# Will this change to a Trainium2 kernel pass its check?

The kernel runs 3 model parts in a row (nomic, lumina, bloom560) on the 8 cores of one Trainium2 chip. It is written with Tile and Bass and kept as a source tree under src/, which a build step joins into one file. The check builds it, runs it in the instruction-level simulator with the race detector on, and compares the outputs with a reference. The source before the change passes.

## The change

~~~diff
--- a/src/common/attention.py
+++ b/src/common/attention.py
@@ -26,7 +26,7 @@
         self.neg = None if self.single else arena.tile(tag + "_neg", [P, 2, nk // chunk, 4], F32)
         self.low = arena.tile(tag + "_low", [P, 2, 4], BF)
         self.maxima, self.ready, self.twinned = {}, {}, {}
-        self.twins_free = None
+        self.twins_free = {}
         self.free = {}
         self.n_score = self.n_st = 0
         self.stored = {}
@@ -61,7 +61,7 @@
         half = self.chunk // 2
         q, k = (x[64:128, :] for x in b.twin)
         src = b.k[0:64, :].rearrange("p (c h n) -> p c h n", h=2, n=half)[:, :, 1]
-        self.pipe.wait("vector", self.twins_free)
+        self.pipe.wait("vector", self.twins_free.get(id(b.q)) or self.twins_free.get(None))
         self.nc.vector.tensor_copy(q, b.q[0:64, :])
         last = self.nc.vector.tensor_copy(k.rearrange("p (c n) -> p c n", n=half), src)
         self.twinned[id(b.twin)] = self.pipe.mark("vector", last)
@@ -96,7 +96,7 @@
     def step(self, i, b, t, tiles):
         nc, pipe, (slot, done) = self.nc, self.pipe, self.waiting.pop(0)
         mix, prob = self.mix[i % 2], self.prob[i % 2]
-        pipe.wait("scalar", done, self.free.get(("prob", i % 2)) if t == 0 else None)
+        pipe.wait("scalar", done, self.free.get(("prob", i % 2)) if t == 0 else None, self.free.pop(("prob", i % 2, t), None))
         made = pipe.mark("scalar", nc.scalar.activation(prob[t][:, : b.w], self.st[slot][:, : b.w], ACT.Exp, scale=self.scale))
         self.free["st", slot] = made
         def add():
@@ -138,6 +138,7 @@
             if blocks[i].twin and all(b.twin is not blocks[i].twin for b in blocks[1:i]):
                 plan.insert(max(0, len(plan) - len(units) - 2), (plan[max(0, len(plan) - len(units) - 2)][0], lambda b=blocks[i]: self.make_twin(b)))
         def take(g):
+            nonlocal plan
             while plan and plan[0][0] <= g:
                 plan.pop(0)[1]()
         self.rows(0, blocks[0])
@@ -148,7 +149,7 @@
         for step in steps[:2]:
             self.scores_t(*step)
         if late:
-            late()
+            plan = sorted(plan + late(), key=lambda entry: entry[0])
         take(-1)
         for g, (i, b, t) in enumerate(steps):
             add = self.step(i, b, t, tiles)
--- a/src/lumina/qkv.py
+++ b/src/lumina/qkv.py
@@ -112,14 +112,18 @@
         for unit, warm in zip(maxima[2:], (2, 5)):
             unit()
             att.keep_warm(warm)
+        att.twins_free[id(self.q[2])] = self.marks["v", TOKENS // P - 2]
         def late():
             self.apply(n - 1)
+            att.free["mix", 0] = att.free["inv", 0] = att.free["inv", 1] = self.marks["normed", n - 1]
             self.rotate(n - 1)
+            for t in (3, 5, 7):
+                att.free["prob", 0, t] = self.marks["turned", n - 1]
+            att.free["prob", 1] = self.marks["turned", n - 1]
+            return [(2, place)]
+        def place():
             self.place(n - 1, True)
-            for i in range(2):
-                att.free["prob", i], att.free["inv", i] = self.marks["turned", n - 1], self.marks["normed", n - 1]
-            att.free["mix", 0], att.free["mix", 1] = self.marks["normed", n - 1], self.marks["home1", n - 1]
-            att.twins_free = self.marks["home1", n - 1]
+            att.free["mix", 1] = att.twins_free[None] = self.marks["home1", n - 1]
         return late
     def tiles(self):
         return (
~~~

## Review

The change splits the late norm and placement work in src/lumina/qkv.py and spreads its marks over new keys in att.free and att.twins_free. This read is to show how src/common/attention.py sets up its tiles, marks and twins before the change.

~~~text
$ cat -n src/common/attention.py | sed -n '1,80p'
1	from typing import Any, Callable, NamedTuple
2	from src.common.kinds import ACT, ALU, AX, BF, EXP_SET, F32, P
3	class Block(NamedTuple):
4	    q: Any
5	    k: Any
6	    v: Callable
7	    q0: int
8	    w: int
9	    top: bool
10	    store: Callable
11	    home: Any = None
12	    twin: Any = None
13	def halves(top):
14	    low, high = slice(0, 64), slice(64, 128)
15	    return (low, high) if top else (high, low)
16	class Attention:
17	    def __init__(self, arena, pipe, consts, tag, nk, chunk, scale, prob1=None):
18	        self.nc, self.pipe, self.consts, self.nk, self.chunk, self.scale = arena.nc, pipe, consts, nk, chunk, scale
19	        self.score = [arena.bank(f"score{i}", [P, 1024]) for i in range(2)]
20	        self.st = [arena.bank(f"st{i}", [P, 512]) for i in range(2)]
21	        self.mix = [arena.bank(f"mix{i}", [P, 512]) for i in range(2)]
22	        self.probs = [arena.tile(f"{tag}_prob{i}", [P, nk // P, 512], BF) for i in range(1 if prob1 else 2)]
23	        self.prob = [[tile[:, t, :] for t in range(nk // P)] for tile in self.probs] + ([prob1] if prob1 else [])
24	        self.inv = [arena.tile(f"{tag}_inv{i}", [P, 512], F32) for i in range(2)]
25	        self.single = nk == chunk
26	        self.neg = None if self.single else arena.tile(tag + "_neg", [P, 2, nk // chunk, 4], F32)
27	        self.low = arena.tile(tag + "_low", [P, 2, 4], BF)
28	        self.maxima, self.ready, self.twinned = {}, {}, {}
29	        self.twins_free = None
30	        self.free = {}
31	        self.n_score = self.n_st = 0
32	        self.stored = {}
33	    def tiles(self):
34	        all3 = ("tensor", "vector", "scalar")
35	        out = [(t, all3) for t in self.score] + [(t, ("tensor", "vector", "scalar")) for t in self.probs]
36	        out += [(t, all3) for t in self.st]
37	        out += [(t, all3) for t in self.mix] + [(t, ("vector", "scalar")) for t in self.inv]
38	        out += [] if self.single else [(self.neg, ("vector",))]
39	        return out + [(self.low, ("tensor", "vector")), (self.consts.low, ("tensor",))]
40	    def score_units(self, i, b):
41	        def unit(t, c):
42	            slot = self.n_score % 2
43	            self.n_score += 1
44	            ps = self.score[slot]
45	            self.pipe.wait("tensor", self.free.get(("score", slot)))
46	            rows, half = slice(b.q0 + t * P, b.q0 + (t + 1) * P), self.chunk // 2
47	            both = ps[:].rearrange("p (h n) -> p h n", h=2)[:, :, :half]
48	            split = b.twin and i > 0
49	            if split:
50	                self.pipe.wait("tensor", self.twinned[id(b.twin)])
51	            for h in range(2):
52	                part, k0 = slice(64 * h, 64 * h + 64) if split else slice(0, P), c * self.chunk + h * half
53	                q, k = (b.twin[0], b.twin[1][part, c * half : (c + 1) * half]) if split and h else (b.q, b.k[part, k0 : k0 + half])
54	                last = self.nc.tensor.matmul(both[:, h], q[part, rows], k, start=True, stop=True)
55	            self.pipe.wait("vector", self.pipe.mark("tensor", last), self.free.get(("low", i % 2)) if self.single else None)
56	            out = self.low[:, i % 2, t : t + 1] if self.single else self.neg[:, i % 2, c, t : t + 1]
57	            best = self.nc.vector.reduce_max(out, both, AX.XY, negate=True)
58	            self.free["score", slot] = self.maxima[i] = self.pipe.mark("vector", best)
59	        return [lambda t=t, c=c: unit(t, c) for c in range(self.nk // self.chunk) for t in range(b.w // P)]
60	    def make_twin(self, b):
61	        half = self.chunk // 2
62	        q, k = (x[64:128, :] for x in b.twin)
63	        src = b.k[0:64, :].rearrange("p (c h n) -> p c h n", h=2, n=half)[:, :, 1]
64	        self.pipe.wait("vector", self.twins_free)
65	        self.nc.vector.tensor_copy(q, b.q[0:64, :])
66	        last = self.nc.vector.tensor_copy(k.rearrange("p (c n) -> p c n", n=half), src)
67	        self.twinned[id(b.twin)] = self.pipe.mark("vector", last)
68	    def rows(self, i, b):
69	        nc, pipe, n, slot = self.nc, self.pipe, b.w // P, self.n_score % 2
70	        self.n_score, self.turned_at, ps = self.n_score + 1, slot, self.score[slot]
71	        low, made = self.low[:, i % 2, :n], self.maxima[i]
72	        if not self.single:
73	            neg = self.neg[:, i % 2]
74	            pipe.wait("vector", made, self.free.get(("low", i % 2)))
75	            made = pipe.mark("vector", nc.vector.tensor_tensor(low, neg[:, 0, :n], neg[:, 1, :n], ALU.min))
76	        pipe.wait("tensor", made, self.free.get(("score", slot)))
77	        for t in range(n):
78	            last = nc.tensor.matmul(ps[64:65, t * P : (t + 1) * P], low[:, t : t + 1], self.consts.ident, start=True, stop=True)
79	        self.turned = self.free["low", i % 2] = pipe.mark("tensor", last)
80	    def copy_rows(self, i, b):
~~~

This read is to show step, the plan list, take and the point where late is called, with the readers of att.free.

~~~text
$ cat -n src/common/attention.py | sed -n '80,159p'
80	    def copy_rows(self, i, b):
81	        nc, pipe = self.nc, self.pipe
82	        engine, copy = ("vector", nc.vector.tensor_copy) if self.single and i else ("scalar", nc.scalar.copy)
83	        pipe.wait(engine, self.turned)
84	        made = pipe.mark(engine, copy(b.q[64:65, b.q0 : b.q0 + b.w], self.score[self.turned_at][64:65, : b.w]))
85	        self.ready[i] = self.free["score", self.turned_at] = made
86	    def next_st(self):
87	        slot = self.n_st % 2
88	        self.n_st += 1
89	        self.pipe.wait("tensor", self.free.get(("st", slot)))
90	        return slot, self.st[slot]
91	    def scores_t(self, i, b, t):
92	        slot, ps = self.next_st()
93	        self.pipe.wait("tensor", self.ready[i])
94	        one = self.nc.tensor.matmul(ps[:, : b.w], b.k[:, t * P : (t + 1) * P], b.q[:, b.q0 : b.q0 + b.w], start=True, stop=True)
95	        self.waiting.append((slot, self.pipe.mark("tensor", one)))
96	    def step(self, i, b, t, tiles):
97	        nc, pipe, (slot, done) = self.nc, self.pipe, self.waiting.pop(0)
98	        mix, prob = self.mix[i % 2], self.prob[i % 2]
99	        pipe.wait("scalar", done, self.free.get(("prob", i % 2)) if t == 0 else None)
100	        made = pipe.mark("scalar", nc.scalar.activation(prob[t][:, : b.w], self.st[slot][:, : b.w], ACT.Exp, scale=self.scale))
101	        self.free["st", slot] = made
102	        def add():
103	            pipe.wait("tensor", made, self.free.get(("mix", i % 2)) if t == 0 else None)
104	            last = nc.tensor.matmul(mix[:, : b.w], b.v(t), prob[t][:, : b.w], start=t == 0, stop=t == tiles - 1)
105	            if t == tiles - 1:
106	                self.free["prob", i % 2] = pipe.mark("tensor", last)
107	        return add
108	    def end(self, i, b, part):
109	        nc, pipe, (good, sums) = self.nc, self.pipe, halves(b.top)
110	        mix, inv = self.mix[i % 2], self.inv[i % 2]
111	        if part == 0:
112	            pipe.wait("scalar", self.free["prob", i % 2], self.free.get(("inv", i % 2)))
113	            self.inverted = pipe.mark("scalar", nc.scalar.activation(inv[good, : b.w], mix[sums, : b.w], ACT.Ln))
114	        elif part == 1:
115	            pipe.wait("scalar", self.inverted)
116	            self.inverted = pipe.mark("scalar", nc.scalar.activation(inv[good, : b.w], inv[good, : b.w], ACT.Exp, scale=-1.0))
117	        else:
118	            pipe.wait("vector", self.inverted)
119	            last = pipe.mark("vector", b.store(nc.vector, mix[good, : b.w], inv[good, : b.w]))
120	            self.free["mix", i % 2] = self.free["inv", i % 2] = last
121	            self.stored[id(b.home)] = (b.home, last)
122	    def begin(self, warm=0):
123	        self.nc.scalar.preload_act_table_set(EXP_SET)
124	        self.keep_warm(warm)
125	    def keep_warm(self, n):
126	        self.pipe.wait("tensor", self.free.get(("mix", 1)))
127	        for _ in range(n):
128	            self.nc.tensor.matmul(self.mix[1][:], self.consts.ident, self.consts.low[:].rearrange("p m n -> p (m n)"), start=True, stop=True)
129	    def run(self, blocks, late=None):
130	        tiles, self.waiting = self.nk // P, []
131	        early, lead = (5, 2) if self.single else (4, 3)
132	        turn_at = lambda i: tiles - early if i else tiles - 3
133	        plan = []
134	        for i in range(1, len(blocks)):
135	            units, last = self.score_units(i, blocks[i]), turn_at(i - 1) - lead
136	            first = tiles if i > 1 else last + 3
137	            plan += [(tiles * (i - 1) + last - (len(units) - 1 - n) * first // len(units), unit) for n, unit in enumerate(units)]
138	            if blocks[i].twin and all(b.twin is not blocks[i].twin for b in blocks[1:i]):
139	                plan.insert(max(0, len(plan) - len(units) - 2), (plan[max(0, len(plan) - len(units) - 2)][0], lambda b=blocks[i]: self.make_twin(b)))
140	        def take(g):
141	            while plan and plan[0][0] <= g:
142	                plan.pop(0)[1]()
143	        self.rows(0, blocks[0])
144	        take(-2)
145	        self.keep_warm(2 if late else 0)
146	        self.copy_rows(0, blocks[0])
147	        steps = [(i, b, t) for i, b in enumerate(blocks) for t in range(tiles)]
148	        for step in steps[:2]:
149	            self.scores_t(*step)
150	        if late:
151	            late()
152	        take(-1)
153	        for g, (i, b, t) in enumerate(steps):
154	            add = self.step(i, b, t, tiles)
155	            if t == turn_at(i) + 1 and i + 1 < len(blocks):
156	                self.copy_rows(i + 1, blocks[i + 1])
157	            if i and t in (0, 2, 3):
158	                self.end(i - 1, blocks[i - 1], (0, 2, 3).index(t))
159	            if t in (1, 3):
~~~

This read is to show what apply, rotate and place in src/lumina/qkv.py write, which tiles they use and which marks they leave.

~~~text
$ cat -n src/lumina/qkv.py | sed -n '1,80p'
1	from src.common import project
2	from src.common.kinds import ACT, ALU, BF, P
3	from src.lumina.config import BLOCK, COLS, HALF_CHUNKS, HEADS, TOKENS
4	from src.lumina.fold import V
5	TILES = ((2, "qk"), (1, "k"), (0, "q"))
6	class Heads:
7	    def __init__(self, nc, arena, consts):
8	        self.nc, self.consts = nc, consts
9	        self.v = arena.tile("l_v", [P, TOKENS // P, HEADS, 128], BF)
10	        for h in range(HEADS):
11	            nc.gpsimd.memset(self.v[:, :, h, 0:64] if h == 1 else self.v[:, :, h, 64:128], 1.0)
12	        self.q, self.k = ([arena.tile(f"l_{key}{h}", [P, TOKENS], BF) for h in range(HEADS)] for key in "qk")
13	        for tile in self.q + self.k:
14	            nc.gpsimd.memset(tile[64:128, :], 0.0)
15	        for tile in self.k:
16	            nc.gpsimd.memset(tile[64:65, :], 1.0)
17	        self.eps = arena.eps[1e-6]
18	        self.homes = {"k": self.k[0:2], "q": self.q[0:2], "qk": (self.q[2], self.k[2])}
19	        self.units = [(at, gain, b) for at, gain in TILES for b in range(2)]
20	        self.marks = {}
21	    def take(self, x, fold, tables):
22	        self.x, self.wf, self.bias, self.bv = x, fold.out, fold.bias, fold.bv
23	        self.tables, self.mats, self.turns = tables.base.tables, tables.mats, tables.tile
24	    def at(self, what, u):
25	        return self.marks.get((what, u))
26	    def project(self, u):
27	        at, _, b = self.units[u]
28	        self.pipe.wait("tensor", self.at("normed", u - 3))
29	        out = self.ps[u % 3].rearrange("p (r n) -> p r n", n=BLOCK)
30	        for c in range(HALF_CHUNKS):
31	            last = self.nc.tensor.matmul(out, self.wf[:, c, 128 * at : 128 * at + 128], self.x[:, 4 * b : 4 * b + 4, c, :],
32	                                         start=c == 0, stop=c == HALF_CHUNKS - 1)
33	        self.pipe.wait("scalar", self.pipe.mark("tensor", last), self.at("ms", u - 2))
34	        one = self.nc.scalar.activation(self.sq[u % 2], self.ps[u % 3], ACT.Square, bias=self.bias[:, at : at + 1])
35	        self.marks["sq", u] = self.pipe.mark("scalar", one)
36	    def values(self, t0):
37	        nc, pipe, v = self.nc, self.pipe, self.v
38	        pipe.wait("tensor", self.at("v", t0 - 2))
39	        for t in range(2):
40	            pairs = [(self.x[:, t0 + t, c, :], self.wf[:, c, V]) for c in range(HALF_CHUNKS)]
41	            last = project.accumulate(nc, self.pv[:, t, :], pairs + [(self.consts.ones_b[0:1, :], self.bv[0:1, :])])
42	        pipe.wait("scalar", pipe.mark("tensor", last))
43	        parts = self.pv.rearrange("p t (h e) -> p t h e", e=64)
44	        nc.scalar.copy(v[:, t0 : t0 + 2, 0:3:2, 0:64], parts[:, :, 0:3:2, :])
45	        self.marks["v", t0] = pipe.mark("scalar", nc.scalar.copy(v[:, t0 : t0 + 2, 1, 64:128], parts[:, :, 1, :]))
46	    def norm(self, u):
47	        nc, pipe, i = self.nc, self.pipe, u % 2
48	        pipe.wait("tensor", self.marks["sq", u], self.at("ln", u - 2))
49	        self.marks["ms", u] = pipe.mark("tensor", nc.tensor.matmul(self.ms[i], self.consts.head_mean, self.sq[i], start=True, stop=True))
50	        pipe.wait("scalar", self.marks["ms", u], self.at("normed", u - 2))
51	        self.marks["ln", u] = pipe.mark("scalar", nc.scalar.activation(self.rms[i], self.ms[i], ACT.Ln, bias=self.eps))
52	        pipe.wait("scalar", self.marks["ln", u])
53	        self.marks["rms", u] = pipe.mark("scalar", nc.scalar.activation(self.rms[i], self.rms[i], ACT.Exp, scale=-0.5))
54	    def apply(self, u):
55	        nc, pipe, i = self.nc, self.pipe, u % 2
56	        pipe.wait("vector", self.marks["rms", u])
57	        at = self.units[u][0]
58	        one = nc.vector.scalar_tensor_tensor(self.nrm[i], self.ps[u % 3], self.bias[:, at : at + 1], self.rms[i], ALU.add, ALU.mult)
59	        self.marks["normed", u] = pipe.mark("vector", one)
60	    def rotate(self, u):
61	        nc, pipe, i = self.nc, self.pipe, u % 2
62	        _, gain, b = self.units[u]
63	        span = slice(512 * b, 512 * b + 512)
64	        pipe.wait("vector", self.marks["normed", u], self.at("turned", u - 2))
65	        for to, table in zip((self.a[i], self.b[i]), self.tables):
66	            one = nc.vector.tensor_tensor(to, self.nrm[i], table[:, span], ALU.mult)
67	        free = [self.at("home0", u - 2), self.at("home1", u - 2)] if u < len(self.units) - 1 else self.marks["v", TOKENS // P - 2]
68	        pipe.wait("tensor", pipe.mark("vector", one), free)
69	        nc.tensor.matmul(self.turn[u], self.mats[gain][0], self.a[i], start=True, stop=False)
70	        one = nc.tensor.matmul(self.turn[u], self.mats[gain][1], self.b[i], start=False, stop=True)
71	        self.marks["turned", u] = pipe.mark("tensor", one)
72	    def place(self, u, alone=False):
73	        nc, pipe = self.nc, self.pipe
74	        _, gain, b = self.units[u]
75	        span = slice(512 * b, 512 * b + 512)
76	        both = ("scalar", nc.scalar.copy), ("scalar", nc.scalar.copy) if alone else ("vector", nc.vector.tensor_copy)
77	        for h, (engine, copy) in enumerate(both):
78	            pipe.wait(engine, self.marks["turned", u])
79	            one = copy(self.homes[gain][h][0:64, span], self.turn[u][64 * h : 64 * h + 64])
80	            self.marks[f"home{h}", u] = pipe.mark(engine, one)
~~~

This read is to show the old late function and the code that follows it, including the tiles method.

~~~text
$ cat -n src/lumina/qkv.py | sed -n '80,159p'
80	            self.marks[f"home{h}", u] = pipe.mark(engine, one)
81	    def run(self, att, maxima):
82	        n, self.pipe = len(self.units), att.pipe
83	        self.sq, self.nrm, self.a, self.b = (att.prob[0][2 * i : 2 * i + 2] for i in range(4))
84	        self.rms = [tile[:] for tile in att.inv]
85	        self.ms = [att.score[0][:, 512 * i : 512 * i + 512] for i in range(2)]
86	        self.turn = [att.st[u % 2][:] for u in range(n - 1)] + [att.mix[1][:]]
87	        self.ps = [att.score[1][:, 0:512], att.score[1][:, 512:1024], att.mix[0][:]]
88	        self.pv = att.mix[1][:, : 2 * COLS].rearrange("p (t n) -> p t n", t=2)
89	        att.n_score = 1
90	        for s in range(n):
91	            if s >= 3:
92	                self.place(s - 3)
93	            if s >= 1:
94	                self.norm(s - 1)
95	            self.project(s)
96	            if s >= 2:
97	                self.rotate(s - 2)
98	                self.values(2 * (s - 2))
99	            if s >= 1:
100	                self.apply(s - 1)
101	        self.rotate(n - 2)
102	        att.free["score", 1] = self.marks["normed", n - 2]
103	        maxima[0]()
104	        self.norm(n - 1)
105	        att.free["score", 0], att.free["mix", 1] = self.marks["ln", n - 1], self.marks["v", TOKENS // P - 2]
106	        att.keep_warm(3)
107	        maxima[1]()
108	        att.keep_warm(1)
109	        for u in (n - 3, n - 2):
110	            self.place(u, True)
111	            att.free["st", u % 2] = self.marks["home1", u]
112	        for unit, warm in zip(maxima[2:], (2, 5)):
113	            unit()
114	            att.keep_warm(warm)
115	        def late():
116	            self.apply(n - 1)
117	            self.rotate(n - 1)
118	            self.place(n - 1, True)
119	            for i in range(2):
120	                att.free["prob", i], att.free["inv", i] = self.marks["turned", n - 1], self.marks["normed", n - 1]
121	            att.free["mix", 0], att.free["mix", 1] = self.marks["normed", n - 1], self.marks["home1", n - 1]
122	            att.twins_free = self.marks["home1", n - 1]
123	        return late
124	    def tiles(self):
125	        return (
126	            [(t, ("tensor", "vector", "scalar")) for t in [*self.q, *self.k, self.x, self.wf]]
127	            + [(t, ("vector",)) for t in self.tables] + [(t, ("tensor",)) for t in (self.turns, self.bv, self.consts.ones_b)]
128	            + [(self.v, ("tensor", "scalar")), (self.bias, ("scalar", "vector")), (self.consts.eps, ("scalar",))]
129	        )
~~~

Those lines show that apply, rotate and place use att.prob[0], att.inv, att.mix and att.st. Hazards: per-tile waits on prob[0], mix[1] under a later place, twins made before readers finish, order of the sorted plan, and score units before place. Where are Attention, Block, twins_free and late used?

~~~text
$ grep -rnE 'Attention\(|Block\(|twins_free|\blate\b|make_twin|twinned|twin=|\.keep_warm|\.stored|prob1' src
src/bloom560/mlp.py:41:    project.keep_warm(nc, arena, consts, "bm", 12)
src/common/attention.py:3:class Block(NamedTuple):
src/common/attention.py:17:    def __init__(self, arena, pipe, consts, tag, nk, chunk, scale, prob1=None):
src/common/attention.py:22:        self.probs = [arena.tile(f"{tag}_prob{i}", [P, nk // P, 512], BF) for i in range(1 if prob1 else 2)]
src/common/attention.py:23:        self.prob = [[tile[:, t, :] for t in range(nk // P)] for tile in self.probs] + ([prob1] if prob1 else [])
src/common/attention.py:28:        self.maxima, self.ready, self.twinned = {}, {}, {}
src/common/attention.py:29:        self.twins_free = None
src/common/attention.py:32:        self.stored = {}
src/common/attention.py:50:                self.pipe.wait("tensor", self.twinned[id(b.twin)])
src/common/attention.py:60:    def make_twin(self, b):
src/common/attention.py:64:        self.pipe.wait("vector", self.twins_free)
src/common/attention.py:67:        self.twinned[id(b.twin)] = self.pipe.mark("vector", last)
src/common/attention.py:121:            self.stored[id(b.home)] = (b.home, last)
src/common/attention.py:124:        self.keep_warm(warm)
src/common/attention.py:129:    def run(self, blocks, late=None):
src/common/attention.py:139:                plan.insert(max(0, len(plan) - len(units) - 2), (plan[max(0, len(plan) - len(units) - 2)][0], lambda b=blocks[i]: self.make_twin(b)))
src/common/attention.py:145:        self.keep_warm(2 if late else 0)
src/common/attention.py:150:        if late:
src/common/attention.py:151:            late()
src/nomic/attend.py:26:    att = Attention(arena, pipe, consts, "n", TOKENS, KEY_CHUNK, SCALE)
src/nomic/attend.py:27:    own = [Block(q[0], k[0], lambda t: v[:, t, 0, :], q0, w, True, _own_store(send[0], q0, w), send[0]) for q0, w in QUERY_BLOCKS]
src/nomic/attend.py:28:    both = [Block(q[1], k[1], lambda t: v[:, t, 1, :], q0, w, False, _shared_store(send[1], q0, consts.mask), send[1])
src/nomic/attend.py:41:                                  *[(x, ("tensor",)) for x in [*k, heads.xt, heads.sel[2]]]], att.stored.values())
src/nomic/qkv.py:65:        warm = lambda n: project.keep_warm(nc, self.arena, self.consts, "turn", n, 1)
src/lumina/mix.py:32:    project.keep_warm(nc, arena, consts, "l_turned0", 8)
src/lumina/attend.py:15:    att = Attention(arena, pipe, consts, "l", TOKENS, TOKENS, SCALE, [flat[:, 512 * t : 512 * t + 512] for t in range(TOKENS // P)])
src/lumina/attend.py:20:        Block(q[h], k[h], lambda t, h=h: v[:, t, h, :], q0, w, h != 1, _store(send[h], h != 1, q0, w), send[h], twins[h])
src/lumina/attend.py:28:            late = heads.run(att, maxima)
src/lumina/attend.py:29:        att.run(blocks, late)
src/lumina/attend.py:30:        pipe.close(att.tiles() + heads.tiles() + [(kt, ("tensor", "vector"))], att.stored.values())
src/lumina/qkv.py:106:        att.keep_warm(3)
src/lumina/qkv.py:108:        att.keep_warm(1)
src/lumina/qkv.py:114:            att.keep_warm(warm)
src/lumina/qkv.py:115:        def late():
src/lumina/qkv.py:122:            att.twins_free = self.marks["home1", n - 1]
src/lumina/qkv.py:123:        return late
~~~

This search is to show where the pipe with wait and mark is defined, so that the meaning of a mark and of a missing mark can be read.

~~~text
$ grep -rnE 'def wait|def mark|class Pipe|class .*Pipe' src
src/schedule.py:151:        def wait():
src/common/pipe.py:2:class Pipe:
src/common/pipe.py:11:    def mark(self, engine, inst):
src/common/pipe.py:15:    def wait(self, engine, *marks):
~~~

The search showed the builder of the lumina Attention in src/lumina/attend.py and the pipe in src/common/pipe.py. This read is to show the block order, the tiles that hold the twins and prob[1], and how the late function is passed.

~~~text
$ cat -n src/lumina/attend.py | sed -n '1,60p'
1	from src.common import exchange
2	from src.common.attention import Attention, Block, halves
3	from src.common.kinds import ALU, BF, P
4	from src.lumina.config import BLOCK, HEADS, QUERY_BLOCKS, SCALE, TOKENS
5	WARM = 14
6	def _store(send, top, q0, w):
7	    good, _ = halves(top)
8	    out = send[good, q0 // BLOCK : (q0 + w) // BLOCK, :]
9	    cut = lambda x: x.rearrange("p (s n) -> p s n", n=BLOCK)
10	    return lambda vector, mix, inv: vector.tensor_tensor(out, cut(mix), cut(inv), ALU.mult)
11	def attend(nc, tc, arena, pipe, consts, heads):
12	    q, k, v = heads.q, heads.k, heads.v
13	    send = [arena.tile(f"l_send{h}", [P if h == 1 else 64, 8, BLOCK], BF) for h in range(HEADS)]
14	    flat = heads.x[:].rearrange("p r c n -> p (r c n)")
15	    att = Attention(arena, pipe, consts, "l", TOKENS, TOKENS, SCALE, [flat[:, 512 * t : 512 * t + 512] for t in range(TOKENS // P)])
16	    kt = arena.tile("l_kt", [P, HEADS, TOKENS // 2], BF)
17	    wf = heads.wf[:].rearrange("p c n -> p (c n)")
18	    twins = [(wf[:, h * TOKENS : (h + 1) * TOKENS], kt[:, h, :]) for h in range(HEADS)]
19	    blocks = [
20	        Block(q[h], k[h], lambda t, h=h: v[:, t, h, :], q0, w, h != 1, _store(send[h], h != 1, q0, w), send[h], twins[h])
21	        for h in (2, 0, 1) for q0, w in QUERY_BLOCKS[h]
22	    ]
23	    pipe.begin()
24	    with tc.tile_critical(name="l_att", done=pipe.done):
25	        att.begin(WARM)
26	        maxima = att.score_units(0, blocks[0])
27	        with nc.named_scope("l_qkv"):
28	            late = heads.run(att, maxima)
29	        att.run(blocks, late)
30	        pipe.close(att.tiles() + heads.tiles() + [(kt, ("tensor", "vector"))], att.stored.values())
31	    recv = [arena.tile(f"l_recv{i}", [P if i == 0 else 64, 8, BLOCK], BF) for i in range(2)]
32	    groups = [[(recv[1][:], send[2][:])], [(recv[0][0:64], send[0][:]), (recv[0][64:128], send[1][64:128])]]
33	    exchange.all_to_all(tc, groups, "R p S n -> S p R n")
34	    return recv
~~~

This read is to show what a mark is, whether it can be false in an or expression, and how a missing mark and a count are handled.

~~~text
$ cat -n src/common/pipe.py | sed -n '1,80p'
1	ENGINES = ("tensor", "vector", "scalar")
2	class Pipe:
3	    def __init__(self, tc, name):
4	        self.nc = tc.nc
5	        self.sems = {e: tc.alloc_semaphore(f"{name}_{e}") for e in ENGINES}
6	        self.begin()
7	    def begin(self):
8	        self.count = dict.fromkeys(ENGINES, 0)
9	        self.seen = {e: dict.fromkeys(ENGINES, 0) for e in ENGINES}
10	        self.done = {}
11	    def mark(self, engine, inst):
12	        inst.then_inc(self.sems[engine], 1)
13	        self.count[engine] += 1
14	        return engine, self.count[engine]
15	    def wait(self, engine, *marks):
16	        for mark in (m for x in marks for m in (x if isinstance(x, list) else [x])):
17	            if mark is not None and self.seen[engine][mark[0]] < mark[1]:
18	                getattr(self.nc, engine).wait_ge(self.sems[mark[0]], mark[1])
19	                self.seen[engine][mark[0]] = mark[1]
20	    def close(self, tiles, early=()):
21	        for engine in ENGINES:
22	            mine = [tile[:] for tile, engines in tiles if engine in engines]
23	            if self.count[engine]:
24	                self.done[(self.sems[engine], self.count[engine])] = mine
25	        for tile, (engine, count) in early:
26	            self.done.setdefault((self.sems[engine], count), []).append(tile[:])
~~~

Marks are tuples, so never false in Python, and one semaphore counts per engine. This read is to show the order within one loop step of take, the score matmuls, the add and the last end.

~~~text
$ cat -n src/common/attention.py | sed -n '150,190p'
150	        if late:
151	            late()
152	        take(-1)
153	        for g, (i, b, t) in enumerate(steps):
154	            add = self.step(i, b, t, tiles)
155	            if t == turn_at(i) + 1 and i + 1 < len(blocks):
156	                self.copy_rows(i + 1, blocks[i + 1])
157	            if i and t in (0, 2, 3):
158	                self.end(i - 1, blocks[i - 1], (0, 2, 3).index(t))
159	            if t in (1, 3):
160	                take(g)
161	            if g + 2 < len(steps):
162	                self.scores_t(*steps[g + 2])
163	            add()
164	            take(g)
165	            if t == turn_at(i) and i + 1 < len(blocks):
166	                self.rows(i + 1, blocks[i + 1])
167	        for part in range(3):
168	            self.end(i, b, part)
169	def bufs(make, tag, nk, chunk, first, last, probs=2):
170	    out = [make(f"{tag}_prob{i}", nk // P * 1024, first, last) for i in range(probs)]
171	    out += [make(f"{tag}_inv{i}", 2048, first, last) for i in range(2)]
172	    out += [] if nk == chunk else [make(tag + "_neg", 8 * (nk // chunk) * 4, first, last)]
173	    return out + [make(tag + "_low", 16, first, last)]
~~~

The mark at src/lumina/qkv.py line 105 depends on the token count. This search is to show the values of TOKENS, BLOCK, HEADS and the other constants of lumina.

~~~text
$ grep -rnE = src/lumina/config.py
1:TOKENS, HALF_DIM, DIM, HIDDEN = 1024, 768, 1536, 4096
2:CHUNKS, HALF_CHUNKS, TILES = DIM // 128, HALF_DIM // 128, TOKENS // 128
3:HEADS, COLS = 3, 192
4:BLOCK = 128
5:SCALE, EPS = 0.125, 1e-6
6:QUERY_BLOCKS = (((0, 512), (512, 512)), ((0, 512), (512, 256), (768, 256)), ((0, 512), (512, 512)))
7:HID_CORE = HIDDEN // 2
8:OUT_PARTS = (1024, 512)
9:LAG = 7
10:MOD_COLS = 9
11:SHIFT_A, SCALE_A, GATE_A, SHIFT_M, SCALE_M, GATE_M = (12 * i for i in range(6))
~~~

Plan keys for block 1 are -1, 0, 2, 3, and the twin of blocks[2] lands at index 3 with key 2, ahead of place. Plan keys around place are twin of q[2] -1, units -1 and 0, twin of q[0] 2, unit 2, place 2, unit 3. The twin of blocks[2] would read q[0] before place writes its second half.

## Verdict

1. The change moves place(5) to plan key 2, splits the prob[0] waits and lets the q[2] twin wait for values mark 6.
2. prob[0]: tiles 0 and 1 are closed by the scalar waits for ms (qkv.py 50); tiles 2, 4 and 6 by place(4) waiting for turned 4 (78); tiles 3, 5 and 7 wait for turned 5.
3. mix[1]: after late, block 1 is the next user, at g = 8, and free["mix", 1] is set at g = 2. Closed.
4. q[2] twin: the q[2] copies of place(0) and place(1) precede values(6) on scalar, and its tensor reads of wf come after project(5). Closed. Marks are tuples, so the or expression works (pipe.py 14).
5. q[0] twin, the heaviest: for block 1, attention.py 135 to 137 give last 3, first 6 and keys -1, 0, 2, 3. With its twin that is five entries; block 2 adds four, so line 139 inserts at 9 - 4 - 2 = 3, with key 2. The stable sort leaves place behind it. Before, late() ran place(5) first and set twins_free to home1. Now make_twin finds neither id(q[0]) nor None, so vector reads q[0][0:64, :] with no wait, while scalar writes columns 512 to 1023 (qkv.py 79), waiting for turned 5 alone. Nothing orders the pair.
6. Vector has two reduce_max ahead of the read, so the write likely comes first in time; a bad read report is the less likely alternative, left open. No cycle of waits was found. Outcome: data race.

Forecast: data race.

## The check

~~~text
tile_stack_nomic_lumina_bloom560.py: 45 modules, 2044 lines
E   concourse.bass_interp.WorkerRaceCondition: Worker process crashed during simulation: 1 (exit code 1), 2 (exit code 1), 3 (exit code 1), 4 (exit code 1), 5 (exit code 1), 6 (exit code 1), 7 (exit code 1), 8 (exit code 1)
E   Worker 1 raised bass_rust.RaceCondition: Single-core race (core 0)
E   READ(l_q0_1354) without proper synchronization with prior op WRITE(l_q0_1354) which is Activation instruction #190, but this READ is only synchronized with Activation instructions through #187.
E   Prior Instruction I-3201 : ACT TensorCopy out=[dt.bfloat16@l_q0_1354_set+512:[[1024, 64], [1, 512]]] in=[dt.float32@mix1_2879_set:[[512, 64], [1, 512]]]  update:S[att_scalar]++1 layer=timed_kernel/l_att
E   Current Instruction I-3194 : DVE TensorCopy out=[dt.bfloat16@l_wf_1782_set+221184:[[3456, 64], [1, 1024]]] in=[dt.bfloat16@l_q0_1354_set:[[1024, 64], [1, 1024]]]  layer=timed_kernel/l_att
E   Prior WRITE AP: PhysicalAccessPattern(ap=[[1024, 64], [1, 512]], offset=512, dtype=dt.bfloat16, dynamic_ap_info=None, memref='l_q0_1354', memsetref='l_q0_1354_set', shape_register=None, bass_ap=None)
E   Current READ AP: PhysicalAccessPattern(ap=[[1024, 64], [1, 1024]], offset=0, dtype=dt.bfloat16, dynamic_ap_info=None, memref='l_q0_1354', memsetref='l_q0_1354_set', shape_register=None, bass_ap=None)
E   Shadow view of prior WRITE:1715
E   Shadow view of current READ:1724
E   Prior Instruction Traceback:
E     File "test_sim_stack_nomic_lumina_bloom560.py", line 1161, in test_tile_stack_nomic_lumina_bloom560
E       _rtest()
E     File "test_sim_stack_nomic_lumina_bloom560.py", line 867, in test_tile_stack_nomic_lumina_bloom560
E       _ret = tile_stack_nomic_lumina_bloom560_kernel(tc, ins, outs)
E     File "src/main.py:17, in tile_stack_nomic_lumina_bloom560_kernel
E       schedule__run(tc, ins, outs)
E     File "src/schedule.py:48, in schedule__run
E       schedule___layers(nc, tc, arena, stream, consts, common_pipe__Pipe(tc, "att"), ins, outs)
E     File "src/schedule.py:127, in schedule___layers
E       recv = lumina_attend__attend(nc, tc, arena, pipe, consts, heads)
E     File "src/lumina/attend.py:29, in lumina_attend__attend
E       att.run(blocks, late)
E     File "src/common/attention.py:165, in run
E       take(g)
E     File "src/common/attention.py:143, in take
E       plan.pop(0)[1]()
E     File "src/lumina/qkv.py:125, in place
E       self.place(n - 1, True)
E     File "src/lumina/qkv.py:79, in place
E       one = copy(self.homes[gain][h][0:64, span], self.turn[u][64 * h : 64 * h + 64])
E   Current Instruction Traceback:
E     File "test_sim_stack_nomic_lumina_bloom560.py", line 1161, in test_tile_stack_nomic_lumina_bloom560
E       _rtest()
E     File "test_sim_stack_nomic_lumina_bloom560.py", line 867, in test_tile_stack_nomic_lumina_bloom560
E       _ret = tile_stack_nomic_lumina_bloom560_kernel(tc, ins, outs)
E     File "src/main.py:17, in tile_stack_nomic_lumina_bloom560_kernel
E       schedule__run(tc, ins, outs)
E     File "src/schedule.py:48, in schedule__run
E       schedule___layers(nc, tc, arena, stream, consts, common_pipe__Pipe(tc, "att"), ins, outs)
E     File "src/schedule.py:127, in schedule___layers
...
E     File "src/common/attention.py:65, in make_twin
E       self.nc.vector.tensor_copy(q, b.q[0:64, :])
E   caused by RuntimeError: in instruction I-3194: OpDebugInfo(OpDebugInfoData { op_name: None, tensorizer_id: None, filename: Some("tile_stack_nomic_lumina_bloom560.py"), lineno: Some(1070), bass_funcname: Some("common_attention__Attention.make_twin"), kernel_name: Some("test_tile_stack_nomic_lumina_bloom560:timed_kernel/l_att"), 
E   (The other workers' errors are in this exception's `raised`, and on stderr.)
1 failed
~~~

## Finding the cause

The check confirmed it: the DVE copy of attention.py line 65 reads l_q0 with no order against the ACT copy of qkv.py line 79, instruction I-3194 traced ahead of I-3201. Does placing the late entry ahead of plan entries of equal key give the q[0] twin its wait?

The message names a race on l_q0: the vector copy in make_twin (src/common/attention.py line 65) reads all 1024 columns, synchronized with Activation only through #187, while the scalar copy #190 of place (src/lumina/qkv.py line 79) writes columns 512 to 1023. The plan holds the twin of q[0] with key 2, inserted at index 3 by line 139. The changed line 152, sorted(plan + late()), is stable, so the returned entry (2, place) lands behind that twin. When the twin is traced, place has not set twins_free[None], and twins_free has no entry for q[0], so line 64 waits for nothing. Putting the entries of late() first in the sort keeps key 2, but runs place before the twin, which then waits for home1; home0 precedes home1 on scalar.

~~~diff
--- a/src/common/attention.py
+++ b/src/common/attention.py
@@ -149,7 +149,7 @@
         for step in steps[:2]:
             self.scores_t(*step)
         if late:
-            plan = sorted(plan + late(), key=lambda entry: entry[0])
+            plan = sorted(late() + plan, key=lambda entry: entry[0])
         take(-1)
         for g, (i, b, t) in enumerate(steps):
             add = self.step(i, b, t, tiles)
~~~

The check likely passes: the twin of q[0] is traced after place(5) and waits for home1, while place stays at key 2 and the q[2] twin still waits for values mark 6 alone. No new cycle is expected, since place waits for turned 5 alone.

~~~text
tile_stack_nomic_lumina_bloom560.py: 45 modules, 2044 lines
Relative error of output 0 in the simulator: 3.917e-03
Relative error of output 1 in the simulator: 4.541e-03
Relative error of output 2 in the simulator: 6.202e-03
1 passed
~~~

## Why

In src/common/attention.py, sorted(plan + late()) is stable, so the entry (2, place) landed behind the twin of q[0], which line 139 had inserted with key 2. When make_twin was traced, twins_free held no entry for q[0] and none under None, so its vector copy of l_q0 carried no wait for the scalar copy of src/lumina/qkv.py line 79. The run raised RaceCondition on that pair, I-3194 against I-3201. With sorted(late() + plan) the check passed; that edit changed both the traced order and the wait for home1, so the runs do not separate the two. In these runs, the twin of q[0] raced when it was traced before place had recorded its mark in twins_free, and the versions in which place was traced first, with that mark recorded, passed.

Read before the verdict: src/common/attention.py:1-80, src/common/attention.py:80-159, src/lumina/qkv.py:1-80, src/lumina/qkv.py:80-159, src/lumina/attend.py:1-60, src/common/pipe.py:1-80, src/common/attention.py:150-190.
